# Will this change to a Trainium2 kernel pass its check?

The kernel runs 4 model parts in a row (lintf, samvit, mingru, tinystar) on the 8 cores of one Trainium2 chip. It is written with Tile and Bass and kept as a source tree under src/, which a build step joins into one file. The check builds it, runs it in the instruction-level simulator with the race detector on, and compares the outputs with a reference. The source before the change passes.

## The change

~~~diff
--- a/src/common/arena.py
+++ b/src/common/arena.py
@@ -2,7 +2,7 @@
 from src.common.isa import BF16, F32
 STAGES = ("l_attend", "l_mlp", "s_attend", "s_mlp", "m_scan", "m_gates", "m_mlp", "t_attend", "t_mlp", "t_sum")
 SIZES = {
-    "const": 19968,
+    "const": 22016,
     "w1": 49152,
     "w2": 61440,
     "w3": 11264,
--- a/src/lintf/mlp.py
+++ b/src/lintf/mlp.py
@@ -49,14 +49,13 @@
     pace(p, 2, 3, t("l.xn"), h2)
     p.dve.after(here)
     return [product(p, slot, there[slot]) for slot in range(2)]
-def send(p, slot, side, part):
+def share(p, slot, side, part):
     t, bank = p.t, p.bank[PARTS[slot]]
     own = 1 - side if slot == 0 else side
     residual = t("l.x1z")[:, bass.ds(own, 1), :].rearrange("p a n -> p (a n)")
     bank.free = p.dve.after(part, p.residual, p.empty).tensor_tensor(t("l.q")[:, slot, :], bank.ap, residual, ALU.add)
-    (sent,) = exchange.swap(p, (f"q{slot}", t("l.qfar")[:, slot, :], t("l.q")[:, slot, :], bank.free))
-    return sent, [sent.there, bank.free]
-def output(p, slot, ready):
+    return f"q{slot}", t("l.qfar")[:, slot, :], t("l.q")[:, slot, :], bank.free
+def output(p, slot, swapped):
     t, s = p.t, slice(slot, slot + 1)
-    return p.dve.after(ready).tensor_tensor(t("l.y")[:, s, :], t("l.q")[:, s, :], t("l.qfar")[:, s, :], ALU.add)
+    return p.dve.after(swapped.there, swapped.ready).tensor_tensor(t("l.y")[:, s, :], t("l.q")[:, s, :], t("l.qfar")[:, s, :], ALU.add)
 
--- a/src/lintf/plan.py
+++ b/src/lintf/plan.py
@@ -1,6 +1,6 @@
 from src.common.arena import pack
 from src.common.isa import BF16, F32
-A, M, SAMVIT = "l_attend", "l_mlp", "s_mlp"
+A, M, SAMVIT, LAST = "l_attend", "l_mlp", "s_mlp", "m_mlp"
 PLAN = [
     *pack("const", 1024, (A, M), [
         ("l.wide_a", (2, 512), BF16),
@@ -18,10 +18,8 @@
         ("l.up", (128, 4, 1024), BF16),
         ("l.down", (128, 8, 512), BF16),
     ]),
-    *pack("w1", 32768, (M, SAMVIT), [
-        ("l.q", (128, 2, 512), BF16),
-        ("l.y", (128, 2, 512), BF16),
-    ]),
+    *pack("w1", 32768, (M, SAMVIT), [("l.q", (128, 2, 512), BF16)]),
+    *pack("const", 19968, (M, LAST), [("l.y", (128, 2, 512), BF16)]),
     *pack("w1", 36864, (A, M), [("l.x1z", (128, 2, 512), F32)]),
     *pack("act", 0, (A, M), [
         ("l.x", (128, 512), BF16),
--- a/src/samvit/mlp.py
+++ b/src/samvit/mlp.py
@@ -40,13 +40,12 @@
     xh = p.dve.after(xn).tensor_scalar(t("s.xh"), row, 0.5, None, ALU.mult)
     p.bank[2 * RESIDUAL].free = p.bank[2 * RESIDUAL + 1].free = xh
     return marks, xh
-def stage(p, heads, gap):
+def stage(p, heads):
     t = p.t
     p.stream.unpark("m.vec", "t.vec")
     x1 = projected(p, heads)
     spin(p, 4, 3)
     h2, xh = norm(p, x1)
-    gap()
     hid = up_gelu(p, t("s.hid"), t("s.h2T"), t("s.up"), t("s.cols"), C.BIAS_UP, (1, 7, 0), h2, [p.stream.mark("s.up0", "s.up1", "s.up2")] * 3, units=hidden(12), order=ORDER)
     roots(p)
     sent = []
--- a/src/schedule.py
+++ b/src/schedule.py
@@ -56,27 +56,23 @@
             parts = l_mlp.stage(p, l_mix.stage(p, k, q, states), lambda: s_attend.ahead(p), lambda: s_attend.prepare(p))
             norm.roots(p)
             p.dve.after(states.here)
-            rows, ready = l_mlp.send(p, 0, side, parts[0])
+            (rows,) = exchange.swap(p, l_mlp.share(p, 0, side, parts[0]))
             p.stream.through("s.up1", after=rows.ready)
-            late = lambda: rest.extend(l_mlp.send(p, 1, side, parts[1]))
             rest = []
-            qk = s_attend.stage(p, l_mlp.output(p, 0, ready), late)
+            qk = s_attend.stage(p, l_mlp.output(p, 0, rows), lambda: rest.append(l_mlp.share(p, 1, side, parts[1])))
             folds = m_windows.prepare(p)
             mT = s_scores.stage(p, qk)
-            (heads,) = exchange.swap(p, ("heads", t("s.other"), t("s.mT").rearrange("p j r -> p (j r)"), mT))
+            heads, others = exchange.swap(p, ("heads", t("s.other"), t("s.mT").rearrange("p j r -> p (j r)"), mT), rest[0])
             p.stream.through("m.wy", after=heads.ready)
             s_mlp.early(p, mT)
-            own = lambda rank: t("l.y")[:, 1 - rank // 4, :]
-            first_out = [(slots.by_rank(p.gathered["y0"]), own)]
-            other_work = lambda: rest.append(exchange.to_first(p, "y0", first_out, l_mlp.output(p, 1, rest[1])))
             p.dve.after(heads.here)
-            halves, tails = s_mlp.stage(p, heads, other_work)
+            halves, tails = s_mlp.stage(p, heads)
             p.stream.through("t.kn1", after=halves.ready)
             ready = m_windows.ahead(p)
             piece = m_windows.stage(p, folds, ready, halves.there)
             p.act.engine.preload_act_table(FN.Silu)
             pieces = exchange.gather(p, "pieces", t("m.pieces"), t("m.piece").rearrange("p k r -> p (k r)"), piece)
-            p.stream.through("m.wo1", after=[pieces.here, rows.here, rest[0].here, rest[2]])
+            p.stream.through("m.wo1", after=[pieces.here, rows.here, others.here])
             y1 = m_windows.rows(p, tails.there)
             t_query.ahead(p)
             p.dve.after(p.stream.mark("t.vec")).tensor_scalar(t("t.eighth"), t("t.rows")[0:2, :], 0.125, None, ALU.mult)
@@ -86,6 +82,8 @@
             norm.roots(p)
             trail = exchange.scatter(p, "trail", t("m.gT"), t("m.g"), g)
             p.stream.through("t.down", after=trail.ready)
+            own = lambda rank: t("l.y")[:, 1 - rank // 4, :]
+            exchange.to_first(p, "y0", [(slots.by_rank(p.gathered["y0"]), own)], l_mlp.output(p, 1, others))
             m_mlp.early(p, y1)
             t_keys.turn(p, range(5, 12), (3, 4, 5, 6))
             warm.spin(p, 1, 1)
~~~

## Review

The diff moves l.y out of w1 to offset 19968 of const, enlarges const to 22016, and keeps the tile alive to stage m_mlp. Which other tiles are packed into const, w1 or neighbouring regions, at which offsets and for which stages?

~~~text
$ grep -rnE 'pack\(|SIZES|STAGES' src
src/tinystar/plan.py:5:    *pack("const", 4608, ("s_attend", S), [
src/tinystar/plan.py:11:    *pack("const", 15616, (FIRST, S), [
src/tinystar/plan.py:17:    *pack("w4", 0, (FIRST, A), [
src/tinystar/plan.py:21:    *pack("w4", 18432, ("s_mlp", A), [("t.kT", (128, 12, 3, 128), BF16)]),
src/tinystar/plan.py:22:    *pack("w1", 36864, ("m_scan", A), [
src/tinystar/plan.py:27:    *pack("w2", 20480, ("m_scan", S), [
src/tinystar/plan.py:32:    *pack("act", 2048, (A, S), [
src/tinystar/plan.py:47:    *pack("act", 4096, (A, S), [
src/tinystar/plan.py:54:    *pack("w2", 0, (A, S), [
src/tinystar/plan.py:58:    *pack("w2", 9216, (M, S), [
src/samvit/plan.py:5:    *pack("const", 7360, (FIRST, M), [
src/samvit/plan.py:13:    *pack("w2", 0, (FIRST, M), [
src/samvit/plan.py:22:    *pack("w4", 18432, (FIRST, A), [("s.hank", (128, 6, 224), BF16)]),
src/samvit/plan.py:23:    *pack("act", 0, (A, M), [
src/samvit/plan.py:27:    *pack("act", 4096, (A, M), [
src/samvit/plan.py:36:    *pack("act", 11392, (A, A), [
src/samvit/plan.py:40:    *pack("act", 11392, (M, M), [
src/common/slots.py:3:PLAN = pack("recv", 0, ("l_attend", "t_sum"), [
src/common/slots.py:15:]) + pack("const", 5504, ("l_attend", "t_sum"), [("t.all", (96, 8, 96), BF16)])
src/common/arena.py:3:STAGES = ("l_attend", "l_mlp", "s_attend", "s_mlp", "m_scan", "m_gates", "m_mlp", "t_attend", "t_mlp", "t_sum")
src/common/arena.py:4:SIZES = {
src/common/arena.py:14:for _name, _size in SIZES.items():
src/common/arena.py:15:    START[_name] = sum(SIZES[k] for k in START)
src/common/arena.py:16:TOTAL = sum(SIZES.values())
src/common/arena.py:18:def pack(region, start, span, items):
src/common/arena.py:24:        out.append((name, START[region] + at, free, shape, dtype, (STAGES.index(span[0]), STAGES.index(span[1]))))
src/common/arena.py:26:    assert at <= SIZES[region], f"{region}: {at} bytes packed, {SIZES[region]} in the region"
src/common/consts.py:5:PLAN = pack("const", 0, (FIRST, LAST), [
src/mingru/plan.py:5:    *pack("const", 1024, ("s_attend", M), [
src/mingru/plan.py:13:    *pack("w3", 0, (FIRST, M), [
src/mingru/plan.py:19:    *pack("w1", 0, ("m_scan", M), [
src/mingru/plan.py:24:    *pack("act", 0, (A, T), [("m.y1", (64, 768), BF16)]),
src/mingru/plan.py:25:    *pack("act", 2048, (A, M), [
src/mingru/plan.py:32:    *pack("act", 5120, (A, M), [
src/mingru/plan.py:40:    *pack("act", 12288, (A, T), [
src/lintf/plan.py:5:    *pack("const", 1024, (A, M), [
src/lintf/plan.py:13:    *pack("w1", 0, (A, M), [
src/lintf/plan.py:21:    *pack("w1", 32768, (M, SAMVIT), [
src/lintf/plan.py:25:    *pack("w1", 36864, (A, M), [("l.x1z", (128, 2, 512), F32)]),
src/lintf/plan.py:26:    *pack("act", 0, (A, M), [
~~~

The grep listed the packs in const: lintf 1024, mingru 1024, tinystar 4608 and 15616, samvit 7360, slots 5504, consts 0; their sizes are still open. What do arena.py's regions hold?

~~~text
$ cat -n src/common/arena.py | sed -n '1,60p'
1	from concourse import mybir
2	from src.common.isa import BF16, F32
3	STAGES = ("l_attend", "l_mlp", "s_attend", "s_mlp", "m_scan", "m_gates", "m_mlp", "t_attend", "t_mlp", "t_sum")
4	SIZES = {
5	    "const": 19968,
6	    "w1": 49152,
7	    "w2": 61440,
8	    "w3": 11264,
9	    "w4": 27648,
10	    "recv": 13632,
11	    "act": 22528,
12	}
13	START = {}
14	for _name, _size in SIZES.items():
15	    START[_name] = sum(SIZES[k] for k in START)
16	TOTAL = sum(SIZES.values())
17	WIDTH = {BF16: 2, F32: 4}
18	def pack(region, start, span, items):
19	    out, at = [], start
20	    for name, shape, dtype in items:
21	        free = WIDTH[dtype]
22	        for n in shape[1:]:
23	            free *= n
24	        out.append((name, START[region] + at, free, shape, dtype, (STAGES.index(span[0]), STAGES.index(span[1]))))
25	        at += (free + 31) // 32 * 32
26	    assert at <= SIZES[region], f"{region}: {at} bytes packed, {SIZES[region]} in the region"
27	    return out
28	def check(plan):
29	    assert len({p[0] for p in plan}) == len(plan), "two tensors of one name"
30	    for i, (a, at, n, _, _, span) in enumerate(plan):
31	        for b, bt, m, _, _, other in plan[:i]:
32	            if at < bt + m and bt < at + n and span[0] <= other[1] and other[0] <= span[1]:
33	                raise AssertionError(f"{a} and {b} share bytes in one stage")
34	class Arena:
35	    def __init__(self, tc, plan, stack):
36	        check(plan)
37	        nc = self.nc = tc.nc
38	        base = (nc.sbuf_base + 63) // 64 * 64
39	        pad = base - nc.sbuf_base
40	        stack.enter_context(nc.sbuf_tensor("arena", [128, TOTAL + pad], mybir.dt.uint8))
41	        self.plan = {p[0]: p for p in plan}
42	        self.base, self.placed = base, {}
43	        self.pairs = [stack.enter_context(nc.psum_tensor(f"pair{i}", [128, 2, 512], F32)) for i in range(4)]
44	    def ap(self, name):
45	        if name not in self.placed:
46	            _, at, _, shape, dtype, _ = self.plan[name]
47	            self.placed[name] = self.nc.alloc_sbuf_tensor_at(name, list(shape), dtype, offset=self.base + at)
48	        t = self.placed[name]
49	        return t[tuple(slice(None) for _ in shape_of(t))]
50	def shape_of(t):
51	    return t.shape
~~~

From the same grep, tinystar's pack at const 15616 is the highest one below 19968. Where does it end?

~~~text
$ cat -n src/tinystar/plan.py | sed -n '1,35p'
1	from src.common.arena import pack
2	from src.common.isa import BF16, F32
3	FIRST, A, M, S = "l_attend", "t_attend", "t_mlp", "t_sum"
4	PLAN = [
5	    *pack("const", 4608, ("s_attend", S), [
6	        ("t.cols", (128, 40), F32),
7	        ("t.tall", (39, 128), BF16),
8	        ("t.sel", (12, 96), BF16),
9	        ("t.swap", (128, 128), BF16),
10	    ]),
11	    *pack("const", 15616, (FIRST, S), [
12	        ("t.rows", (4, 768), BF16),
13	        ("t.eighth", (2, 768), BF16),
14	        ("t.pick", (12, 96), F32),
15	        ("t.void", (1, 63), BF16),
16	    ]),
17	    *pack("w4", 0, (FIRST, A), [
18	        ("t.kn", (128, 12, 6, 64), BF16),
19	        ("t.vn", (128, 12, 6, 64), BF16),
20	    ]),
21	    *pack("w4", 18432, ("s_mlp", A), [("t.kT", (128, 12, 3, 128), BF16)]),
22	    *pack("w1", 36864, ("m_scan", A), [
23	        ("t.wq", (128, 6, 768), BF16),
24	        ("t.wk", (128, 6, 2, 64), BF16),
25	        ("t.wv", (128, 6, 64), BF16),
26	    ]),
27	    *pack("w2", 20480, ("m_scan", S), [
28	        ("t.wo", (128, 6, 768), BF16),
29	        ("t.up", (128, 6, 384), BF16),
30	        ("t.down", (128, 3, 768), BF16),
31	    ]),
32	    *pack("act", 2048, (A, S), [
33	        ("t.c", (128, 6, 12), F32),
34	        ("t.sq", (128, 6, 12), BF16),
35	        ("t.cg", (128, 6, 12), F32),
~~~

From the same grep, mingru packs w1 from offset 0 from stage m_scan on, and l.q and l.y lay in w1 at 32768. Does that mingru pack reach 32768, and so l.q, which the diff leaves in w1?

~~~text
$ cat -n src/mingru/plan.py | sed -n '1,45p'
1	from src.common.arena import pack
2	from src.common.isa import BF16, F32
3	FIRST, A, G, M, T = "l_attend", "m_scan", "m_gates", "m_mlp", "t_attend"
4	PLAN = [
5	    *pack("const", 1024, ("s_attend", M), [
6	        ("m.tall", (6, 128), BF16),
7	        ("m.wide", (1, 512), BF16),
8	        ("m.rows", (1, 512), BF16),
9	        ("m.cols", (128, 15), F32),
10	        ("m.fold", (128, 64), BF16),
11	        ("m.order", (64, 40), BF16),
12	    ]),
13	    *pack("w3", 0, (FIRST, M), [
14	        ("m.wy", (128, 4, 128), BF16),
15	        ("m.wu", (128, 4, 128), BF16),
16	        ("m.wf", (128, 4, 128), BF16),
17	        ("m.wo", (128, 8, 512), BF16),
18	    ]),
19	    *pack("w1", 0, ("m_scan", M), [
20	        ("m.gate", (128, 4, 1536), BF16),
21	        ("m.up", (128, 4, 1536), BF16),
22	        ("m.down", (128, 12, 512), BF16),
23	    ]),
24	    *pack("act", 0, (A, T), [("m.y1", (64, 768), BF16)]),
25	    *pack("act", 2048, (A, M), [
26	        ("m.xq", (128, 4, 40), BF16),
27	        ("m.sq", (128, 4, 40), BF16),
28	        ("m.xg", (128, 4, 40), F32),
29	        ("m.root", (128, 40), F32),
30	        ("m.piece", (128, 4, 40), BF16),
31	    ]),
32	    *pack("act", 5120, (A, M), [
33	        ("m.th", (128, 320), F32),
34	        ("m.keep", (128, 320), F32),
35	        ("m.feed", (128, 320), F32),
36	        ("m.trail", (128, 320), F32),
37	        ("m.side", (128, 320), F32),
38	        ("m.g", (128, 8, 40), BF16),
39	    ]),
40	    *pack("act", 12288, (A, T), [
41	        ("m.sg", (128, 12, 40), F32),
42	        ("m.hid", (128, 12, 40), BF16),
43	        ("m.h2T", (128, 4, 40), BF16),
44	        ("m.yT", (128, 4, 40), BF16),
45	        ("m.y2", (40, 512), BF16),
~~~

The diff rewrites the exchange order in src/schedule.py: heads and q1 now share one swap, and output of slot 1 with to_first y0 moves behind trail. What stands before and after these lines?

~~~text
$ cat -n src/schedule.py | sed -n '22,101p'
22	from src.tinystar import keys as t_keys
23	from src.tinystar import loads as t_loads
24	from src.tinystar import mlp as t_mlp
25	from src.tinystar import plan as t_plan
26	from src.tinystar import query as t_query
27	from src.tinystar import total as t_total
28	PLAN = [*consts.PLAN, *slots.PLAN, *l_plan.PLAN, *s_plan.PLAN, *m_plan.PLAN, *t_plan.PLAN]
29	def fill(p, core):
30	    s_small, s_weights = s_loads.batches(p, core)
31	    m_small, gates, m_wo, m_mlp_weights = m_loads.batches(p)
32	    t_small, keys, values, t_first, t_late = t_loads.batches(p, core)
33	    for small in (s_small, m_small, t_small):
34	        p.stream.park(small)
35	    for batches in (s_weights, gates, keys, m_wo, m_mlp_weights, t_first, values, t_late):
36	        p.stream.add(batches)
37	def run(tc, ins, outs):
38	    with ExitStack() as stack, tc.manual_schedule():
39	        p = Program(tc, ins, outs, PLAN, stack)
40	        t, nc = p.t, p.nc
41	        p.stream.add(l_loads.batches(p))
42	        side = nc.vector.snap(nc.vector.partition_id() // 4)
43	        p.gathered = slots.gathered(p)
44	        with p.section("stack"):
45	            p.stream.through("l.rows2")
46	            core = nc.sync.partition_id()
47	            fill(p, core)
48	            norm.roots(p)
49	            consts.make(p)
50	            nc.gpsimd.remote_dma_hostgen_rebase()
51	            k, mine = l_attend.stage(p)
52	            q, states = l_mix.summed(p, mine)
53	            s_attend.empty(p)
54	            p.stream.unpark("s.vec", "s.rows")
55	            p.stream.through("l.down1", after=states.ready)
56	            parts = l_mlp.stage(p, l_mix.stage(p, k, q, states), lambda: s_attend.ahead(p), lambda: s_attend.prepare(p))
57	            norm.roots(p)
58	            p.dve.after(states.here)
59	            rows, ready = l_mlp.send(p, 0, side, parts[0])
60	            p.stream.through("s.up1", after=rows.ready)
61	            late = lambda: rest.extend(l_mlp.send(p, 1, side, parts[1]))
62	            rest = []
63	            qk = s_attend.stage(p, l_mlp.output(p, 0, ready), late)
64	            folds = m_windows.prepare(p)
65	            mT = s_scores.stage(p, qk)
66	            (heads,) = exchange.swap(p, ("heads", t("s.other"), t("s.mT").rearrange("p j r -> p (j r)"), mT))
67	            p.stream.through("m.wy", after=heads.ready)
68	            s_mlp.early(p, mT)
69	            own = lambda rank: t("l.y")[:, 1 - rank // 4, :]
70	            first_out = [(slots.by_rank(p.gathered["y0"]), own)]
71	            other_work = lambda: rest.append(exchange.to_first(p, "y0", first_out, l_mlp.output(p, 1, rest[1])))
72	            p.dve.after(heads.here)
73	            halves, tails = s_mlp.stage(p, heads, other_work)
74	            p.stream.through("t.kn1", after=halves.ready)
75	            ready = m_windows.ahead(p)
76	            piece = m_windows.stage(p, folds, ready, halves.there)
77	            p.act.engine.preload_act_table(FN.Silu)
78	            pieces = exchange.gather(p, "pieces", t("m.pieces"), t("m.piece").rearrange("p k r -> p (k r)"), piece)
79	            p.stream.through("m.wo1", after=[pieces.here, rows.here, rest[0].here, rest[2]])
80	            y1 = m_windows.rows(p, tails.there)
81	            t_query.ahead(p)
82	            p.dve.after(p.stream.mark("t.vec")).tensor_scalar(t("t.eighth"), t("t.rows")[0:2, :], 0.125, None, ALU.mult)
83	            t_keys.turn(p, range(0, 5), (4, 5, 6, 7))
84	            warm.spin(p, 1, 2)
85	            g = m_scan.stage(p, pieces, ready)
86	            norm.roots(p)
87	            trail = exchange.scatter(p, "trail", t("m.gT"), t("m.g"), g)
88	            p.stream.through("t.down", after=trail.ready)
89	            m_mlp.early(p, y1)
90	            t_keys.turn(p, range(5, 12), (3, 4, 5, 6))
91	            warm.spin(p, 1, 1)
92	            y2 = m_mlp.stage(p, trail)
93	            t_query.prepare(p, pieces.here)
94	            q, k, hT = t_query.stage(p, y2)
95	            outs = [(slots.by_fours(p.gathered[name]), lambda rank, name=name: t("m." + name)) for name in ("y1", "y2")]
96	            mT = t_attend.stage(p, q, k, hT, lambda: exchange.to_first(p, "y1y2", outs, [y1, m_mlp.output(p)]))
97	            h2 = t_mlp.project(p, mT)
98	            h2s = exchange.gather(p, "h2s", t("t.h2s"), t("t.h2T").rearrange("p k r -> p (k r)"), h2)
99	            for name in ("y1", "y2"):
100	                p.foreign += [(m.sem, m.count, p.gathered[name]) for m in h2s.ready]
101	            t_mlp.rows(p)
~~~

tinystar/plan.py showed const ends below 19968: t.rows 1536, t.eighth 1536, t.pick 384, t.void 128 from 15616 end at 19200. The new risk is w1: m.down starts at 24576 and runs to 36864, over l.q at 32768. When does p.stream.through issue a load, and what does after do?

~~~text
$ cat -n src/common/stream.py | sed -n '1,70p'
1	from src.common.isa import F32
2	from src.common.lanes import Mark
3	RING = 32
4	IN_FLIGHT = 4_000_000
5	class Batch:
6	    def __init__(self, name, loads, queue="sync"):
7	        self.name, self.loads, self.queue = name, loads, queue
8	class Stream:
9	    def __init__(self, program):
10	        self.nc = program.nc
11	        self.ring = [program.tc.alloc_semaphore(f"load{i}") for i in range(RING)]
12	        self.order, self.issued, self.parked = [], 0, {}
13	        self.begin()
14	    def begin(self):
15	        self.count, self.live, self.done, self.flying = [0] * RING, {}, [], []
16	    def add(self, batches):
17	        self.order += batches
18	    def through(self, name, after=None):
19	        self.hold(after)
20	        while True:
21	            batch = self.order.pop(0)
22	            self.issue(batch)
23	            if batch.name == name:
24	                return
25	    def park(self, batches):
26	        self.parked |= {b.name: b for b in batches}
27	    def unpark(self, *names):
28	        for name in names:
29	            self.issue(self.parked.pop(name))
30	    def hold(self, marks):
31	        for mark in marks if isinstance(marks, list) else [marks]:
32	            if mark is not None:
33	                self.nc.sync.wait_ge(mark.sem, mark.count)
34	    def issue(self, batch):
35	        self.live[batch.name] = self.load(batch.loads, getattr(self.nc, batch.queue))
36	    def load(self, loads, engine):
37	        slot = self.issued % RING
38	        self.issued += 1
39	        if self.count[slot]:
40	            engine.wait_ge(self.ring[slot], self.count[slot])
41	        self.count[slot] += 16 * len(loads)
42	        mark = Mark(self.ring[slot], self.count[slot])
43	        if engine is self.nc.sync:
44	            self.make_room(sum(size_of(dst) for dst, _ in loads), mark)
45	        for dst, src in loads:
46	            engine.dma_start(out=dst, in_=src).then_inc(self.ring[slot], 16)
47	        self.done += [(mark, dst) for dst, _ in loads]
48	        return mark
49	    def make_room(self, size, mark):
50	        while self.flying and sum(n for n, _ in self.flying) + size > IN_FLIGHT:
51	            _, oldest = self.flying.pop(0)
52	            self.nc.sync.wait_ge(oldest.sem, oldest.count)
53	        self.flying.append((size, mark))
54	    def mark(self, *names):
55	        return [self.live.get(n) for n in names]
56	    def finish(self, done):
57	        for mark, ap in self.done:
58	            t = ap.tensor
59	            done.setdefault((mark.sem, mark.count), []).append(t[tuple(slice(None) for _ in t.shape)])
60	def size_of(ap):
61	    n = 4 if ap.dtype == F32 else 2
62	    for k in ap.shape:
63	        n *= k
64	    return n
~~~

Lines 33 to 36 and 79 to 88 of schedule.py queue m_mlp_weights after m_wo and stop at m.wo1 and then at t.down. Which batches load m.gate, m.up and m.down, and under which names?

~~~text
$ grep -rnE '"m\.(gate|up|down|wo)|m_mlp_weights|"t\.(down|kn|vn|wq|wo|up)|l\.q\b|"l\.q"|"l\.y"' src
src/tinystar/query.py:34:        q = chain(p, qb.ap[:, j * B : j * B + B], cols_by(t("t.hT"), t("t.wq"), tile(j)), [hT, p.stream.mark("t.wq0", "t.wq1"), qb.free])
src/tinystar/query.py:56:    vb.free = p.dve.after(v).tensor_copy(t("t.vnew"), vb.ap[:B, 0:64])
src/tinystar/query.py:64:            m = (lane if b == seqs[-1] else lane.quiet).matmul(out, t("ident")[:B, b : b + 1], t("t.vnew"), start=True, stop=True)
src/tinystar/query.py:70:    dst = p.t("t.vn")[64:65, seqs[0] : seqs[-1] + 1, 5, :]
src/tinystar/query.py:71:    p.bank[bank].free = p.act.after(m, p.stream.mark("t.vn0", "t.vn1", "t.vn2")).copy(dst, src)
src/tinystar/mlp.py:13:    m = turned_product(p, bank, t("t.wo"), [(k, t("t.mT")[:, k, :]) for k in range(6)], B, 6, [mT, p.stream.mark("t.wo0", "t.wo1", "t.wo2")])
src/tinystar/mlp.py:30:    hid = up_gelu(p, t("t.hid"), x, t("t.up"), t("t.cols"), C.BIAS_UP, (0, 1, 3), h2s.there, [p.stream.mark("t.up")] * 3, per_bank=1)
src/tinystar/mlp.py:33:        steps = [(t("t.hid")[:, j, :], t("t.down")[:, j, C.COLS[c]], hid[j], p.stream.mark("t.down")) for j in range(3)]
src/tinystar/plan.py:18:        ("t.kn", (128, 12, 6, 64), BF16),
src/tinystar/plan.py:19:        ("t.vn", (128, 12, 6, 64), BF16),
src/tinystar/plan.py:23:        ("t.wq", (128, 6, 768), BF16),
src/tinystar/plan.py:28:        ("t.wo", (128, 6, 768), BF16),
src/tinystar/plan.py:29:        ("t.up", (128, 6, 384), BF16),
src/tinystar/plan.py:30:        ("t.down", (128, 3, 768), BF16),
src/tinystar/plan.py:40:        ("t.vnew", (12, 64), BF16),
src/tinystar/loads.py:40:        *cache(p, core, "k", t("t.kn")),
src/tinystar/loads.py:42:    values = cache(p, core, "v", t("t.vn"))
src/tinystar/loads.py:45:        *[deep("wo", "w_o", k, k + 2, f"wo{k // 2}") for k in (0, 2, 4)], deep("up", "w_up", 0, 6), Batch("t.down", [(t("t.down"), plain(i("w_down")))])]
src/tinystar/attend.py:39:            lane = p.pe.after(m, p.stream.mark("t.vn0", "t.vn1", "t.vn2"), v if j == 5 else None, p.bank[MIX].free)
src/tinystar/attend.py:41:            r = (lane if last else lane.quiet).matmul(out[rows, :], t("t.prT")[:n, g, j, rows], t("t.vn")[:n, b, j, :], start=g == 0 and j == 0, stop=j == 5, skip_group_check=True)
src/tinystar/keys.py:9:            lane = p.pe.after(ready, p.stream.mark(f"t.kn{b // 4}"), bank.free)
src/tinystar/keys.py:10:            src = t("t.kn")[:, b, 2 * i : 2 * i + 2, :].rearrange("p j e -> p (j e)")
src/tinystar/keys.py:16:    landed = p.stream.mark(*[f"t.kn{m}" for m in range(seqs[0] // 4, seqs[-1] // 4 + 1)])
src/tinystar/keys.py:17:    return p.dve.after(landed).tensor_copy(t("t.kn")[64:128, s, 5, :], t("t.kn")[0:64, s, 5, :])
src/samvit/mlp.py:15:    t, x = p.t, p.t("l.y")[:, 0, :]
src/samvit/attend.py:35:    x = t("l.y")[:, 0:1, :]
src/schedule.py:31:    m_small, gates, m_wo, m_mlp_weights = m_loads.batches(p)
src/schedule.py:35:    for batches in (s_weights, gates, keys, m_wo, m_mlp_weights, t_first, values, t_late):
src/schedule.py:69:            own = lambda rank: t("l.y")[:, 1 - rank // 4, :]
src/schedule.py:74:            p.stream.through("t.kn1", after=halves.ready)
src/schedule.py:79:            p.stream.through("m.wo1", after=[pieces.here, rows.here, rest[0].here, rest[2]])
src/schedule.py:88:            p.stream.through("t.down", after=trail.ready)
src/mingru/mlp.py:18:        for b, w, landed in ((gb, t("m.gate"), p.stream.mark("m.gate0", "m.gate1")), (ub, t("m.up"), p.stream.mark("m.up0", "m.up1"))):
src/mingru/mlp.py:31:    m = turned_product(p, bank, t("m.wo"), steps, rows, 4, [trail.there, p.stream.mark("m.wo0", "m.wo1")], onto=True)
src/mingru/mlp.py:38:    steps = [(j, t("m.hid")[:, j, :], hid[j // PART], p.stream.mark(f"m.down{j // 4}")) for j in range(PART * len(RING))]
src/mingru/mlp.py:39:    m = turned_product(p, bank, t("m.down"), steps, rows, 4, onto=True)
src/mingru/plan.py:17:        ("m.wo", (128, 8, 512), BF16),
src/mingru/plan.py:20:        ("m.gate", (128, 4, 1536), BF16),
src/mingru/plan.py:21:        ("m.up", (128, 4, 1536), BF16),
src/mingru/plan.py:22:        ("m.down", (128, 12, 512), BF16),
(45 lines in all)
~~~

The diff replaces separate swaps by one swap with two items and uses ready, here and there of its results. Where are swap, to_first, scatter and gather defined, and where do they appear in src?

~~~text
$ grep -rnE 'def (swap|to_first|scatter|gather|send|post|through|mark|by_rank|stage)\(|exchange\.[a-z_]+\(' src
src/tinystar/query.py:26:def stage(p, y2):
src/tinystar/total.py:3:def stage(p, shares):
src/tinystar/mlp.py:27:def stage(p, h2s):
src/tinystar/attend.py:57:def stage(p, q, k, hT, gap):
src/samvit/mlp.py:43:def stage(p, heads, gap):
src/samvit/mlp.py:58:        sent.append(exchange.scatter(p, f"halves{c}", t(f"s.halves{c}"), t("s.part")[:, C.COLS[c]], m, "R (m S j) c -> S (R m j) c", m=4, j=4))
src/samvit/scores.py:32:def stage(p, qk):
src/samvit/attend.py:69:def stage(p, rows, gap):
src/schedule.py:66:            (heads,) = exchange.swap(p, ("heads", t("s.other"), t("s.mT").rearrange("p j r -> p (j r)"), mT))
src/schedule.py:71:            other_work = lambda: rest.append(exchange.to_first(p, "y0", first_out, l_mlp.output(p, 1, rest[1])))
src/schedule.py:78:            pieces = exchange.gather(p, "pieces", t("m.pieces"), t("m.piece").rearrange("p k r -> p (k r)"), piece)
src/schedule.py:87:            trail = exchange.scatter(p, "trail", t("m.gT"), t("m.g"), g)
src/schedule.py:96:            mT = t_attend.stage(p, q, k, hT, lambda: exchange.to_first(p, "y1y2", outs, [y1, m_mlp.output(p)]))
src/schedule.py:98:            h2s = exchange.gather(p, "h2s", t("t.h2s"), t("t.h2T").rearrange("p k r -> p (k r)"), h2)
src/schedule.py:104:            shares = exchange.scatter(p, "shares", t("t.shares"), t("t.part"), part, "R p (S c) -> S p R c")
src/schedule.py:105:            exchange.gather(p, "all", t("t.all"), t("t.y"), t_total.stage(p, shares))
src/common/slots.py:19:def by_rank(gathered):
src/common/stream.py:18:    def through(self, name, after=None):
src/common/stream.py:54:    def mark(self, *names):
src/common/exchange.py:29:def gather(p, name, every, mine, ready, pattern="R p f -> S p R f"):
src/common/exchange.py:31:def scatter(p, name, out, mine, ready, pattern="R p S f -> S p R f", **sizes):
src/common/exchange.py:33:def swap(p, *sends):
src/common/exchange.py:57:def to_first(p, name, pieces, ready):
src/mingru/windows.py:16:def stage(p, folds, ready, halves):
src/mingru/mlp.py:27:def stage(p, trail):
src/mingru/scan.py:4:def stage(p, pieces, columns_ready):
src/lintf/mix.py:26:    shares = exchange.scatter(p, "parts", t("l.shares"), t("l.mine").rearrange("p j f -> p (j f)"), mine, "R (S q) f -> S (R q) f", q=16)
src/lintf/mix.py:30:    return q, exchange.gather(p, "states", t("l.state").rearrange("p j f -> p (j f)"), t("l.sum"), bank.free, "R q f -> S (R q) f")
src/lintf/mix.py:52:def stage(p, k, q, states):
src/lintf/mlp.py:39:def stage(p, x1, gap, behind):
src/lintf/mlp.py:43:    there, here = exchange.share(p, "h2", [t("l.h2s")[:, k, :] for k in range(2)], t("l.h2T").rearrange("p k r -> p (k r)"), h2)
src/lintf/mlp.py:52:def send(p, slot, side, part):
src/lintf/mlp.py:57:    (sent,) = exchange.swap(p, (f"q{slot}", t("l.qfar")[:, slot, :], t("l.q")[:, slot, :], bank.free))
src/lintf/attend.py:47:def stage(p):
~~~

stream.py lines 18 to 33 showed that through puts the given waits on nc.sync once and then issues every batch up to the name; no wait on an l.q reader is added. What do ready, here and there of a two-item swap mean, and what does to_first wait for?

~~~text
$ cat -n src/common/exchange.py | sed -n '1,75p'
1	from concourse.libnrt import CoreAddress, get_dma_mask_from_physical, logical_to_physical_core_id
2	from concourse.replica_groups import get_cc_xor_peer_info
3	from src.common.isa import GROUP
4	from src.common.lanes import Mark
5	CORES_PER_NODE = 128
6	TO_FIRST = 4 * 16 + 4 * 8
7	class Sent:
8	    def __init__(self, here, there, ready):
9	        self.here, self.there, self.ready = here, there, ready
10	def _semaphores(p, name):
11	    return [p.tc.alloc_semaphore(f"{name}_{end}", fresh=True) for end in ("in", "out")]
12	def _track(p, arrived, n, dst, sent, m, src, ready):
13	    p.foreign += [(arrived, n, dst), (sent, m, src)]
14	    return Sent(Mark(sent, m), Mark(arrived, n), flat(ready))
15	def flat(marks):
16	    if isinstance(marks, (list, tuple)):
17	        return [m for part in marks for m in flat(part)]
18	    return [] if marks is None else [marks]
19	def _broadcast(p, name, dst, src, ready, **how):
20	    arrived, sent = _semaphores(p, name)
21	    pool, last = p.nc.gpsimd, flat(ready)
22	    p.pool.after(last[:-1])
23	    if not p.entered:
24	        how["bir_kernel_barrier"], p.entered = GROUP, True
25	    trigger = pool.remote_dma_broadcast_einops(dst, src, remote_sem=arrived, local_sem=sent, **how)
26	    if last:
27	        trigger.wait_op(last[-1].sem, last[-1].count, "sem-ge")
28	    return _track(p, arrived, trigger.ins.remote_sem_inc(), dst, sent, pool.remote_dma_broadcast_local_sem_inc, src, ready)
29	def gather(p, name, every, mine, ready, pattern="R p f -> S p R f"):
30	    return _broadcast(p, name, every, mine, ready, repeat=pattern)
31	def scatter(p, name, out, mine, ready, pattern="R p S f -> S p R f", **sizes):
32	    return _broadcast(p, name, out, mine, ready, rearrange=pattern, sizes=sizes or None)
33	def swap(p, *sends):
34	    ends = [_semaphores(p, name) for name, *_ in sends]
35	    pool = p.nc.gpsimd
36	    for arm in pool.switch_core_id(n=CORES_PER_NODE):
37	        peer = get_cc_xor_peer_info(arm.logical, 4)
38	        for (arrived, sent), (_, theirs, mine, ready) in zip(ends, sends):
39	            for m in flat(ready):
40	                pool.wait_ge(m.sem, m.count)
41	            pool.remote_dma(theirs, mine, remote_sem=arrived, local_sem=sent, pid=peer.peer_pid, routing_id=peer.peer_routing_id, dma_engine_mask=peer.peer_dma_mask)
42	    n = bin(peer.peer_dma_mask).count("1")
43	    return [_track(p, arrived, n, theirs, sent, n, mine, ready) for (arrived, sent), (_, theirs, mine, ready) in zip(ends, sends)]
44	def share(p, name, slots, mine, ready):
45	    ends = [_semaphores(p, f"{name}{k}") for k in range(2)]
46	    pool, sent = p.nc.gpsimd, ends[0][1]
47	    for arm in pool.switch_core_id(n=CORES_PER_NODE):
48	        peer, self_ = get_cc_xor_peer_info(arm.logical, 4), CoreAddress.from_physical(logical_to_physical_core_id(arm.logical))
49	        slot = 1 - arm.logical % 8 // 4
50	        for m in flat(ready):
51	            pool.wait_ge(m.sem, m.count)
52	        for pid, rid, mask in ((peer.peer_pid, peer.peer_routing_id, peer.peer_dma_mask), (self_.pnc, self_.rid, 0xFFFF & ~peer.peer_dma_mask)):
53	            pool.remote_dma(slots[slot], mine, remote_sem=ends[slot][0], local_sem=sent, pid=pid, routing_id=rid, dma_engine_mask=mask)
54	    n = bin(peer.peer_dma_mask).count("1")
55	    p.foreign += [(ends[k][0], n, slots[k]) for k in range(2)] + [(sent, 16, mine)]
56	    return [Mark(end[0], n) for end in ends], Mark(sent, 16)
57	def to_first(p, name, pieces, ready):
58	    arrived, sent = _semaphores(p, name)
59	    pool = p.nc.gpsimd
60	    for arm in pool.switch_core_id(n=CORES_PER_NODE):
61	        rank = arm.logical % 8
62	        here, there = (logical_to_physical_core_id(k) for k in (arm.logical, arm.logical - rank))
63	        first, mask = CoreAddress.from_physical(there), get_dma_mask_from_physical(here, there)
64	        for m in flat(ready):
65	            pool.wait_ge(m.sem, m.count)
66	        for gathered, mine in pieces:
67	            pool.remote_dma(gathered[rank], mine(rank), remote_sem=arrived, local_sem=sent, pid=first.pnc, routing_id=first.rid, dma_engine_mask=mask)
68	        own = len(pieces) * bin(mask).count("1")
69	        if rank:
70	            pool.nop().then_inc(arrived, len(pieces) * TO_FIRST)
71	        if own < len(pieces) * 16:
72	            pool.nop().then_inc(sent, len(pieces) * 16 - own)
73	    for gathered, mine in pieces:
74	        p.foreign += [(arrived, len(pieces) * TO_FIRST, gathered), (sent, len(pieces) * 16, mine(0))]
75	    return Mark(sent, len(pieces) * 16)
~~~

The first 40 of 45 lines printed no line of a mingru loads file, though line 31 of schedule.py calls m_loads.batches. In which order and under which names does that file put gates, m_wo and m_mlp_weights?

~~~text
$ grep -rnE . src/mingru/loads.py
1:from src.common.stream import Batch
2:from src.common.vectors import pieces, plain, tall_loads, tiled, wide_loads
3:def batches(p):
4:    i, t = (lambda n: p.ins["mingru_" + n]), p.t
5:    w = lambda name, src: Batch("m." + name, [(t("m." + name), tiled(i(src)))])
6:    def deep(name, src, tiles, step):
7:        return [Batch(f"m.{name}{k // step}", pieces(t("m." + name), plain(i(src)), k, k + step, 2)) for k in range(0, tiles, step)]
8:    vec = tall_loads([i("b_u"), i("b_f"), i("g_m")], t("m.tall")) + wide_loads([i("g_a")], t("m.wide")) + wide_loads([i("b_o")], t("m.rows"))
9:    gates = [w("wf", "w_f"), w("wu", "w_u"), w("wy", "w_y")]
10:    return [Batch("m.vec", vec, "scalar")], gates, deep("wo", "w_o", 8, 4), deep("gate", "w_mgate", 4, 2) + deep("up", "w_mup", 4, 2) + deep("down", "w_mdown", 12, 4)
~~~

schedule.py line 85 calls m_scan.stage before trail is scattered, and the changed order puts the slot 1 output after trail. Which engine writes the last part of g, and so what does trail.ready order against the vector engine?

~~~text
$ cat -n src/mingru/scan.py | sed -n '1,40p'
1	from src.common.isa import ALU, FN
2	from src.common.mm import chain
3	from src.mingru import config as C
4	def stage(p, pieces, columns_ready):
5	    t, cols = p.t, p.t("m.cols")
6	    f, u, y = (p.bank[b].ap[:, 0 : C.LENGTH] for b in (4, 5, 6))
7	    x = t("m.pieces").rearrange("p r (k m j) -> p k m r j", k=4, j=4)
8	    over = lambda w: [(w[:, k, :], x[:, k, :, :, :]) for k in range(4)]
9	    mf, mu, my = chain(p, f, over(t("m.wf")), [pieces.there, p.stream.mark("m.wf", "m.wu", "m.wy"), [p.bank[b].free for b in (4, 5, 6)]]), chain(p, u, over(t("m.wu"))), chain(p, y, over(t("m.wy")))
10	    th, keep, feed, trail, side = (t("m." + n) for n in ("th", "keep", "feed", "trail", "side"))
11	    a = p.act.after(mf, columns_ready).activation(th, f, FN.Tanh, bias=cols[:, C.SHIFTED : C.SHIFTED + 1], scale=0.5)
12	    k = p.act.after(a).activation(keep, th, FN.Identity, bias=p.t("eps")[:, 2:3], scale=0.5)
13	    b = p.dve.after(a).tensor_scalar(feed, th, -0.5, 0.5, ALU.mult, ALU.add)
14	    d = p.dve.after(mu, b).scalar_tensor_tensor(feed, u, cols[:, C.BIAS_U : C.BIAS_U + 1], feed, ALU.add, ALU.mult)
15	    s = p.act.after(my).activation(side, y, FN.Silu)
16	    p.bank[4].free, p.bank[5].free, p.bank[6].free = a, d, s
17	    d = p.dve.after(k, d).tensor_tensor_scan(trail, keep, feed, 0.0, ALU.mult, ALU.add)
18	    split = lambda x, first, n: x[:, first : first + 8 * n].rearrange("p (m s j) -> p s m j", s=8, j=4)
19	    for dst, first, n in ((slice(0, C.CRIT), 8 * C.REST, C.CRIT), (slice(C.CRIT, C.ROWS), 0, C.REST)):
20	        out = t("m.g")[:, :, dst].rearrange("p s (m j) -> p s m j", j=4)
21	        m = p.dve.after(d, s).tensor_tensor(out, split(trail, first, n), split(side, first, n), ALU.mult)
22	    return m
~~~

loads.py line 10 cuts m.down into three batches of four tiles, so m.down2 starts at 24576 + 8*1024 = 32768, on l.q; scan.py line 21 showed the vector engine writing g, before the moved l.q read. How many SBUF bytes has a partition against the new total 207680?

~~~text
$ grep -rnE '(KiB|KB|kB|MiB|bytes).{0,40}partition|partition.{0,40}(KiB|KB|kB|bytes)|[Rr]ace.?detect|[Hh]appens.before' docs
(library or docs, not printed)
~~~

memories/01-sbuf.md line 22 puts about 208 KiB of a partition at a kernel's disposal, above the 207680 bytes of the new regions, so memory likely suffices; no printed line showed how the detector judges DMA pairs. Where l.qfar lies is left open. The deciding pair is the m.down2 load and the slot 1 read of l.q. Does the check report that pair?

## Verdict

1. The change moves l.y to const 19968, merges the q1 and heads swaps, and runs output(1) with the y0 transfer after the t.down loads are issued.
2. Before, schedule.py line 79 held nc.sync on rest[2], the y0 sent mark. to_first waits for output(1) (exchange.py 64-65), so the vector read of l.q was ordered before later loads.
3. Now the hold for m.wo1 waits for others.here, which covers the q1 transfer out of l.q, not the later vector read.
4. l.q stays at w1 32768, 2048 bytes. m.down starts at 12288 + 12288 = 24576; m.down2 writes from 24576 + 8*1024 = 32768 to 36864 (mingru/plan.py 19-23, loads.py 10). arena.check misses this because l.q is declared only to s_mlp.
5. schedule.py 35 queues m_mlp_weights after m_wo, so m.down2 is issued by through("t.down"). Its own wait, as before the change, is trail.ready, the vector write of g (scan.py 21). output(1) follows g on that engine; stream.py 18-53 adds only load waits. The slot 1 read of 33792 to 34816 and the load are unordered: the race should fire, even if timing likely lets the read go first.
6. const: the tiles from 15616 end at 19200, below l.y. Size: 207680 bytes, under about 208 KiB, likely fits. Swap: q1's wait adds no cycle in the printed lines. l.qfar's placement was not read and stays open; it weighs less.

Forecast: data race.

## The check

~~~text
tile_stack_lintf_samvit_mingru_tinystar.py: 46 modules, 1728 lines
E   concourse.bass_interp.WorkerRaceCondition: Worker process crashed during simulation: 1 (exit code 1), 2 (exit code 1), 3 (exit code 1), 4 (exit code 1), 5 (exit code 1), 6 (exit code 1), 7 (exit code 1), 8 (exit code 1)
E   Worker 1 raised bass_rust.RaceCondition: Single-core race (core 0)
E   WRITE(timed_kernel/m.down_149) without proper synchronization with prior op READ(timed_kernel/l.q_1253) which is DVE instruction #70, but this WRITE is only synchronized with DVE instructions through #69. The current op is SDMA packets on HWDGE queue of SP (qSPDynamicHW) engines 0,1,2,3,4,5,6,7,8,9,10,11,12,13,14,15 (#71 on engine 0).
E   Prior Instruction I-2997 : DVE TensorTensor wait:S[q1_in]>=8 out=[dt.bfloat16@timed_kernel/l.y_1667_set+512:[[1024, 128], [1, 512]]] in=[dt.bfloat16@timed_kernel/l.q_1253_set+512:[[1024, 128], [1, 512]], dt.bfloat16@timed_kernel/l.qfar_1255_set+512:[[1024, 128], [1, 512]]] op=AluOpType.add  update:S[lane_dve]++1 layer=timed_kernel
E   Current Instruction I-2956 :  SP DMACopy wait:S[load12]>=32 out=[dt.bfloat16@timed_kernel/m.down_149_set+4096:[[6144, 128], [512, 2], [1, 512]]] in=[dt.bfloat16@mingru_w_mdown_set+524288:[[512, 128], [65536, 2], [1, 512]]] queue=qSPDynamicHW mode=Copy oob_is_err=True cce_op=AluOpType.bypass single_packet=False ant_dge_precooked=True  update:S[load12]+=16 layer=timed_kernel
E   Prior READ AP: PhysicalAccessPattern(ap=[[1024, 128], [1, 512]], offset=512, dtype=dt.bfloat16, dynamic_ap_info=None, memref='timed_kernel/l.q_1253', memsetref='timed_kernel/l.q_1253_set', shape_register=None, bass_ap=None)
E   Current WRITE AP: PhysicalAccessPattern(ap=[[6144, 128], [512, 2], [1, 512]], offset=4096, dtype=dt.bfloat16, dynamic_ap_info=None, memref='timed_kernel/m.down_149', memsetref='timed_kernel/m.down_149_set', shape_register=None, bass_ap=None)
E   Shadow view of prior READ:497
E   Shadow view of current WRITE:1013
E   Prior Instruction Traceback:
E     File "test_sim_stack_lintf_samvit_mingru_tinystar.py", line 1161, in test_tile_stack_lintf_samvit_mingru_tinystar
E       _rtest()
E     File "test_sim_stack_lintf_samvit_mingru_tinystar.py", line 867, in test_tile_stack_lintf_samvit_mingru_tinystar
E       _ret = tile_stack_lintf_samvit_mingru_tinystar_kernel(tc, ins, outs)
E     File "src/main.py:16, in tile_stack_lintf_samvit_mingru_tinystar_kernel
E       schedule__run(tc, ins, outs)
E     File "src/schedule.py:86, in schedule__run
E       common_exchange__to_first(p, "y0", [(common_slots__by_rank(p.gathered["y0"]), own)], lintf_mlp__output(p, 1, others))
E     File "src/lintf/mlp.py:60, in lintf_mlp__output
E       return p.dve.after(swapped.there, swapped.ready).tensor_tensor(t("l.y")[:, s, :], t("l.q")[:, s, :], t("l.qfar")[:, s, :], common_isa__ALU.add)
E     File "src/common/lanes.py:38, in <lambda>
E       return lambda *args, **how: self.issue(op, True, args, how)
E     File "src/common/lanes.py:30, in issue
E       inst = getattr(self.engine, op)(*args, **how)
E   Current Instruction Traceback:
E     File "test_sim_stack_lintf_samvit_mingru_tinystar.py", line 1161, in test_tile_stack_lintf_samvit_mingru_tinystar
E       _rtest()
E     File "test_sim_stack_lintf_samvit_mingru_tinystar.py", line 867, in test_tile_stack_lintf_samvit_mingru_tinystar
E       _ret = tile_stack_lintf_samvit_mingru_tinystar_kernel(tc, ins, outs)
E     File "src/main.py:16, in tile_stack_lintf_samvit_mingru_tinystar_kernel
E       schedule__run(tc, ins, outs)
E     File "src/schedule.py:84, in schedule__run
E       p.stream.through("t.down", after=trail.ready)
E     File "src/common/stream.py:22, in through
E       self.issue(batch)
E     File "src/common/stream.py:35, in issue
E       self.live[batch.name] = self.load(batch.loads, getattr(self.nc, batch.queue))
E     File "src/common/stream.py:46, in load
E       engine.dma_start(out=dst, in_=src).then_inc(self.ring[slot], 16)
E   caused by RuntimeError: in instruction I-2956: OpDebugInfo(OpDebugInfoData { op_name: None, tensorizer_id: None, filename: Some("tile_stack_lintf_samvit_mingru_tinystar.py"), lineno: Some(149), bass_funcname: Some("common_stream__Stream.load"), kernel_name: Some("test_tile_stack_lintf_samvit_mingru_tinystar:timed_kernel"), 
E   (The other workers' errors are in this exception's `raised`, and on stderr.)
1 failed
~~~

## Finding the cause

The output names m.down write I-2956 at schedule.py line 84 against the l.q read I-2997 at line 86, as traced. Where does l.qfar lie, and where are the p.foreign entries consumed that to_first and swap add?

~~~text
$ grep -rnE 'l\.qfar|foreign|by_rank' src
src/schedule.py:86:            exchange.to_first(p, "y0", [(slots.by_rank(p.gathered["y0"]), own)], l_mlp.output(p, 1, others))
src/schedule.py:98:                p.foreign += [(m.sem, m.count, p.gathered[name]) for m in h2s.ready]
src/common/slots.py:7:    ("l.qfar", (128, 2, 512), BF16),
src/common/slots.py:19:def by_rank(gathered):
src/common/exchange.py:13:    p.foreign += [(arrived, n, dst), (sent, m, src)]
src/common/exchange.py:55:    p.foreign += [(ends[k][0], n, slots[k]) for k in range(2)] + [(sent, 16, mine)]
src/common/exchange.py:74:        p.foreign += [(arrived, len(pieces) * TO_FIRST, gathered), (sent, len(pieces) * 16, mine(0))]
src/common/program.py:34:            self.foreign = []
src/common/program.py:37:            for sem, count, ap in self.foreign:
src/lintf/mlp.py:57:    return f"q{slot}", t("l.qfar")[:, slot, :], t("l.q")[:, slot, :], bank.free
src/lintf/mlp.py:60:    return p.dve.after(swapped.there, swapped.ready).tensor_tensor(t("l.y")[:, s, :], t("l.q")[:, s, :], t("l.qfar")[:, s, :], ALU.add)
~~~

The traceback names src/common/lanes.py lines 30 and 38 for the output instruction. What mark does such an issue return, and can p.stream.hold, which uses mark.sem and mark.count, take it?

~~~text
$ cat -n src/common/lanes.py | sed -n '1,60p'
1	EPOCH = [0]
2	class Mark:
3	    def __init__(self, sem, count):
4	        self.sem, self.count, self.epoch = sem, count, EPOCH[0]
5	class Quiet:
6	    def __init__(self, lane):
7	        self.lane = lane
8	    def __getattr__(self, op):
9	        return lambda *args, **how: self.lane.issue(op, False, args, how)
10	class Lane:
11	    def __init__(self, name, engine, sem):
12	        self.name, self.engine, self.sem = name, engine, sem
13	        self.quiet = Quiet(self)
14	        self.begin()
15	    def begin(self):
16	        self.count, self.covered, self.seen, self.touched = 0, True, {}, {}
17	    def after(self, *marks):
18	        for m in marks:
19	            if isinstance(m, (list, tuple)):
20	                self.after(*m)
21	            elif m is not None and m.epoch == EPOCH[0] and self.seen.get(id(m.sem), 0) < m.count:
22	                self.engine.wait_ge(m.sem, m.count)
23	                self.seen[id(m.sem)] = m.count
24	        return self
25	    def issue(self, op, marked, args, how):
26	        for a in (*args, *how.values()):
27	            tensor = getattr(a, "tensor", None)
28	            if tensor is not None and tensor.name not in self.touched:
29	                self.touched[tensor.name] = a
30	        inst = getattr(self.engine, op)(*args, **how)
31	        self.covered = marked
32	        if not marked:
33	            return None
34	        inst.then_inc(self.sem, 1)
35	        self.count += 1
36	        return Mark(self.sem, self.count)
37	    def __getattr__(self, op):
38	        return lambda *args, **how: self.issue(op, True, args, how)
~~~

The message's traceback names schedule.py lines 84 and 86 of the changed file. What are the exact lines there now, between the scan stage and m_mlp.early?

~~~text
$ cat -n src/schedule.py | sed -n '54,115p'
54	            p.stream.unpark("s.vec", "s.rows")
55	            p.stream.through("l.down1", after=states.ready)
56	            parts = l_mlp.stage(p, l_mix.stage(p, k, q, states), lambda: s_attend.ahead(p), lambda: s_attend.prepare(p))
57	            norm.roots(p)
58	            p.dve.after(states.here)
59	            (rows,) = exchange.swap(p, l_mlp.share(p, 0, side, parts[0]))
60	            p.stream.through("s.up1", after=rows.ready)
61	            rest = []
62	            qk = s_attend.stage(p, l_mlp.output(p, 0, rows), lambda: rest.append(l_mlp.share(p, 1, side, parts[1])))
63	            folds = m_windows.prepare(p)
64	            mT = s_scores.stage(p, qk)
65	            heads, others = exchange.swap(p, ("heads", t("s.other"), t("s.mT").rearrange("p j r -> p (j r)"), mT), rest[0])
66	            p.stream.through("m.wy", after=heads.ready)
67	            s_mlp.early(p, mT)
68	            p.dve.after(heads.here)
69	            halves, tails = s_mlp.stage(p, heads)
70	            p.stream.through("t.kn1", after=halves.ready)
71	            ready = m_windows.ahead(p)
72	            piece = m_windows.stage(p, folds, ready, halves.there)
73	            p.act.engine.preload_act_table(FN.Silu)
74	            pieces = exchange.gather(p, "pieces", t("m.pieces"), t("m.piece").rearrange("p k r -> p (k r)"), piece)
75	            p.stream.through("m.wo1", after=[pieces.here, rows.here, others.here])
76	            y1 = m_windows.rows(p, tails.there)
77	            t_query.ahead(p)
78	            p.dve.after(p.stream.mark("t.vec")).tensor_scalar(t("t.eighth"), t("t.rows")[0:2, :], 0.125, None, ALU.mult)
79	            t_keys.turn(p, range(0, 5), (4, 5, 6, 7))
80	            warm.spin(p, 1, 2)
81	            g = m_scan.stage(p, pieces, ready)
82	            norm.roots(p)
83	            trail = exchange.scatter(p, "trail", t("m.gT"), t("m.g"), g)
84	            p.stream.through("t.down", after=trail.ready)
85	            own = lambda rank: t("l.y")[:, 1 - rank // 4, :]
86	            exchange.to_first(p, "y0", [(slots.by_rank(p.gathered["y0"]), own)], l_mlp.output(p, 1, others))
87	            m_mlp.early(p, y1)
88	            t_keys.turn(p, range(5, 12), (3, 4, 5, 6))
89	            warm.spin(p, 1, 1)
90	            y2 = m_mlp.stage(p, trail)
91	            t_query.prepare(p, pieces.here)
92	            q, k, hT = t_query.stage(p, y2)
93	            outs = [(slots.by_fours(p.gathered[name]), lambda rank, name=name: t("m." + name)) for name in ("y1", "y2")]
94	            mT = t_attend.stage(p, q, k, hT, lambda: exchange.to_first(p, "y1y2", outs, [y1, m_mlp.output(p)]))
95	            h2 = t_mlp.project(p, mT)
96	            h2s = exchange.gather(p, "h2s", t("t.h2s"), t("t.h2T").rearrange("p k r -> p (k r)"), h2)
97	            for name in ("y1", "y2"):
98	                p.foreign += [(m.sem, m.count, p.gathered[name]) for m in h2s.ready]
99	            t_mlp.rows(p)
100	            warm.spin(p, 6, 2)
101	            part = t_mlp.stage(p, h2s)
102	            shares = exchange.scatter(p, "shares", t("t.shares"), t("t.part"), part, "R p (S c) -> S p R c")
103	            exchange.gather(p, "all", t("t.all"), t("t.y"), t_total.stage(p, shares))
104	        with tc.If(core == 0):
105	            outputs.copy(p, p.outs[0], p.gathered["y0"], 8)
106	            outputs.copy(p, p.outs[1], p.gathered["y1"], 4)
107	            n = 8 * m_config.CRIT
108	            outputs.copy(p, p.outs[2][m_config.LENGTH - n :, :], p.gathered["y2"][:n, :], 3)
109	            outputs.copy(p, p.outs[2][: m_config.LENGTH - n, :], p.gathered["y2"][n:, :], 7)
110	        nc.scalar.dma_start(out=p.outs[3], in_=t("t.all").rearrange("p s c -> p (s c)"))
~~~

The first grep showed a recv pack of full span starting at line 3 of common/slots.py. Does that pack hold l.qfar, so that no later tile lands on it?

~~~text
$ cat -n src/common/slots.py | sed -n '1,30p'
1	from src.common.arena import pack
2	from src.common.isa import BF16
3	PLAN = pack("recv", 0, ("l_attend", "t_sum"), [
4	    ("l.shares", (128, 260), BF16),
5	    ("l.state", (128, 4, 65), BF16),
6	    ("l.h2s", (128, 2, 512), BF16),
7	    ("l.qfar", (128, 2, 512), BF16),
8	    ("s.other", (128, 384), BF16),
9	    ("s.halves0", (128, 512), BF16),
10	    ("s.halves1", (128, 256), BF16),
11	    ("m.pieces", (128, 8, 160), BF16),
12	    ("m.gT", (128, 8, 40), BF16),
13	    ("t.h2s", (128, 8, 72), BF16),
14	    ("t.shares", (96, 8, 96), BF16),
15	]) + pack("const", 5504, ("l_attend", "t_sum"), [("t.all", (96, 8, 96), BF16)])
16	OUTPUTS = {"y0": (1024, 512), "y1": (512, 768), "y2": (320, 512)}
17	def gathered(p):
18	    return {n: p.nc.dram_tensor("gathered_" + n, list(s), BF16)[:, :] for n, s in OUTPUTS.items()}
19	def by_rank(gathered):
20	    return gathered.rearrange("(r p) f -> r p f", r=8)
21	def by_fours(gathered):
22	    return gathered.rearrange("(m r j) f -> r m j f", r=8, j=4)
~~~

slots.py line 7 keeps l.qfar in recv over the full span, and lanes.py line 36 returns a Mark with sem and count, so hold can take the output's mark. How does program.py consume p.foreign, and does the later y0 still get its wait before the copies at schedule.py line 105?

~~~text
$ cat -n src/common/program.py | sed -n '15,70p'
15	        self.lanes = {k: Lane(k, e, tc.alloc_semaphore("lane_" + k)) for k, e in engines.items()}
16	        self.pe, self.act, self.dve, self.pool = (self.lanes[k] for k in engines)
17	        self.arena = Arena(tc, plan, stack)
18	        self.pairs = self.arena.pairs
19	        self.bank = [Bank(self.pairs[i // 2][:, i % 2, :]) for i in range(8)]
20	        self.stream = Stream(self)
21	        self.entered = False
22	    def t(self, name):
23	        return self.arena.ap(name)
24	    @contextmanager
25	    def section(self, name):
26	        done = {}
27	        EPOCH[0] += 1
28	        with self.tc.tile_critical(name=name, done=done):
29	            for lane in self.lanes.values():
30	                lane.begin()
31	            for bank in self.bank:
32	                bank.free = None
33	            self.stream.begin()
34	            self.foreign = []
35	            yield
36	            self.stream.finish(done)
37	            for sem, count, ap in self.foreign:
38	                done.setdefault((sem, count), []).append(whole(ap))
39	            for lane in self.lanes.values():
40	                assert lane.covered, f"{name}: the last instructions of {lane.name} raise nothing"
41	                if lane.count:
42	                    done.setdefault((lane.sem, lane.count), []).extend(whole(a) for a in lane.touched.values())
43	def whole(ap):
44	    t = ap.tensor
45	    return t[tuple(slice(None) for _ in t.shape)]
~~~

program.py lines 37 and 38 turn each p.foreign entry into a completion condition of the section, so y0 keeps its wait before the copies. The missing order is on nc.sync only. Does a hold on the slot 1 sum's own mark, added at the t.down loads, remove the reported race without bringing another error?

The message names the DMA write of m.down from byte 8192 of each partition's row, so m.down2 at w1 32768, against DVE instruction 70, the slot 1 read of l.q; the write is synchronized through 69. schedule.py line 84 issues that load after trail.ready, the mark of g. Line 86 issues the sum after g on the same engine, so g's mark does not cover it. Before the change, line 79 held nc.sync on rest[2], the y0 sent mark, and to_first waits for the sum, which ordered the read before m.down2. The change dropped that wait, kept the one on the q1 transfer out of l.q (rest[0].here, now others.here), and moved the sum behind the load. The patch issues the sum right after trail and holds nc.sync on its mark; y0 stays late.

~~~diff
--- a/src/schedule.py
+++ b/src/schedule.py
@@ -81,9 +81,10 @@
             g = m_scan.stage(p, pieces, ready)
             norm.roots(p)
             trail = exchange.scatter(p, "trail", t("m.gT"), t("m.g"), g)
-            p.stream.through("t.down", after=trail.ready)
+            y0 = l_mlp.output(p, 1, others)
+            p.stream.through("t.down", after=[*trail.ready, y0])
             own = lambda rank: t("l.y")[:, 1 - rank // 4, :]
-            exchange.to_first(p, "y0", [(slots.by_rank(p.gathered["y0"]), own)], l_mlp.output(p, 1, others))
+            exchange.to_first(p, "y0", [(slots.by_rank(p.gathered["y0"]), own)], y0)
             m_mlp.early(p, y1)
             t_keys.turn(p, range(5, 12), (3, 4, 5, 6))
             warm.spin(p, 1, 1)
~~~

The check likely passes. The sum takes its place directly after g on the vector engine, nc.sync waits for its mark before m.gate0 through t.down are loaded, and m.down2 then follows the read of l.q. No cycle of waits is visible, because the sum waits only for g's engine order and the q1 exchange.

~~~text
tile_stack_lintf_samvit_mingru_tinystar.py: 46 modules, 1729 lines
Relative error of output 0 in the simulator: 3.418e-03
Relative error of output 1 in the simulator: 4.466e-03
Relative error of output 2 in the simulator: 5.445e-03
Relative error of output 3 in the simulator: 6.453e-03
1 passed
~~~

The fix was run again with one part left out at a time (lines of the changed kernel):
- src/schedule.py:84: needed; without it: E   NameError: name 'y0' is not defined
- src/schedule.py:86: needed; without it: E   concourse.bass_interp.WorkerRaceCondition: Worker process crashed during simulation: 1 (exit code 1), 2 (exit code 1), 3 (exit code 1), 4 (exit code 1), 5 (exit code 1), 6 (exit code 1), 7 (exit c

## Why

In src/lintf/plan.py l.q stays in w1 at 32768, where the last third of m.down also lies. Before the change, schedule.py line 79 held nc.sync on y0's sent mark, and to_first waits for the slot 1 sum, which reads l.q. The change drops that wait and issues the sum after the t.down loads, whose hold is g's mark; g precedes the sum. The check raised RaceCondition: the m.down write was synchronized through DVE instruction 69, and the read was 70. Issuing the sum first and holding nc.sync on its mark passed. The runs do not isolate hold from move: one part left out gave a NameError, the other a WorkerRaceCondition with its pair cut off. Here the load over l.q passed when nc.sync's earlier waits covered the slot 1 sum, and raced when they did not.

Read before the verdict: src/common/arena.py:1-60, src/tinystar/plan.py:1-35, src/mingru/plan.py:1-45, src/schedule.py:22-101, src/common/stream.py:1-70, src/common/exchange.py:1-75, src/mingru/scan.py:1-40.
